# Will this change to a Trainium2 kernel pass its check?

The kernel runs 3 model parts in a row (wan, longf, mobilellm) on the 8 cores of one Trainium2 chip. It is written with Tile and Bass and kept as a source tree under src/, which a build step joins into one file. The check builds it, runs it in the instruction-level simulator with the race detector on, and compares the outputs with a reference. The source before the change passes.

## The change

~~~diff
--- /dev/null
+++ b/src/common/lines.py
@@ -0,0 +1,47 @@
+from contextlib import contextmanager
+class Line:
+    def __init__(self, engine, sem):
+        self.engine, self.sem, self.n = engine, sem, 0
+    def did(self, inst, by=1):
+        inst.then_inc(self.sem, by)
+        self.n += by
+        return self.n
+    def after(self, line, n=None):
+        self.engine.wait_ge(line.sem, line.n if n is None else n)
+class Section:
+    def __init__(self, kit):
+        nc, sem = kit.nc, kit.sems
+        self.kit, self.done, self.loaded, self.read = kit, {}, {}, {}
+        self.pe, self.dve, self.act = Line(nc.tensor, sem["pe"]), Line(nc.vector, sem["dve"]), Line(nc.scalar, sem["act"])
+        self.pool, self.sp = Line(nc.gpsimd, sem["pool"]), Line(nc.sync, sem["sp"])
+    def finish(self, line, *tensors, n=None):
+        self.done.setdefault((line.sem, line.n if n is None else n), []).extend(t[:] for t in tensors)
+    def weights(self, name):
+        stream = self.kit.stream
+        slot = stream.slot(name)
+        if slot in self.loaded:
+            self.pe.engine.wait_ge(stream.sems[slot], self.loaded[slot])
+        return stream.get(name)
+    def drop(self, name, line=None, n=None):
+        stream, line = self.kit.stream, line or self.pe
+        n = line.n if n is None else n
+        slot = stream.slot(name)
+        self.read[slot] = (line, n)
+        self.sp.after(line, n)
+        count = stream.release_into(name, self.loaded.get(slot, 0))
+        if count:
+            self.loaded[slot] = count
+    def close(self):
+        stream = self.kit.stream
+        for slot, (line, n) in self.read.items():
+            if slot not in self.loaded:
+                self.finish(line, stream.slots[slot], n=n)
+        for slot, n in self.loaded.items():
+            self.done.setdefault((stream.sems[slot], n), []).append(stream.slots[slot][:])
+@contextmanager
+def section(kit, name):
+    s = Section(kit)
+    with kit.tc.tile_critical(name=name, done=s.done):
+        yield s
+        s.close()
+
--- a/src/common/stream.py
+++ b/src/common/stream.py
@@ -14,6 +14,7 @@
         self.at = {load.name: i for i, load in enumerate(loads)}
         assert len(self.at) == len(loads)
         self.issued, self.released = 0, 0
+        self.sems = [kit.tc.alloc_semaphore(f"slot{i}") for i in range(RING_SLOTS)]
     def view(self, i):
         load = self.loads[i]
         n = 1
@@ -27,6 +28,19 @@
         for dst, src in self.loads[i].parts(self.view(i)):
             self.nc.sync.dma_start(out=dst, in_=src)
         self.issued += 1
+    def slot(self, name):
+        return self.at[name] % RING_SLOTS
+    def release_into(self, name, count):
+        assert self.at[name] == self.released, (name, self.loads[self.released].name)
+        self.released += 1
+        if self.issued >= len(self.loads):
+            return 0
+        i = self.issued
+        for dst, src in self.loads[i].parts(self.view(i)):
+            self.nc.sync.dma_start(out=dst, in_=src).then_inc(self.sems[i % RING_SLOTS], 16)
+            count += 16
+        self.issued += 1
+        return count
     def start(self):
         while self.issued < min(RING_SLOTS, len(self.loads)):
             self.issue()
--- a/src/schedule.py
+++ b/src/schedule.py
@@ -16,6 +16,7 @@
         rows = [(*r, FIRST, LAST) for r in consts.ROWS] + wan.BUFFERS + longf.BUFFERS + mobilellm.BUFFERS
         kit.sb = Arena(ctx, nc, rows, stages)
         kit.ps = kit.sb.ps
+        kit.sems = {name: tc.alloc_semaphore(name) for name in ("pe", "dve", "act", "pool", "sp")}
         kit.pid_sp = nc.sync.partition_id()
         kit.pid_act = nc.scalar.partition_id()
         kit.stream = Stream(kit, wan.loads(kit) + longf.loads(kit) + mobilellm.loads(kit))
--- a/src/wan/attention.py
+++ b/src/wan/attention.py
@@ -1,35 +1,96 @@
 from src.common.base import ACT, ALU, AX, GROUPS
+from src.common.lines import section
 from src.wan import config as C
-def unit(kit, n, h, i):
-    nc, sb = kit.nc, kit.sb
-    s = kit.pair(n % 2)
-    q = sb["q_t"][:, h, i * 128:(i + 1) * 128]
-    nc.tensor.matmul(s[:, 0:512], lhsT=q, rhs=sb["k_own"][:, h, :], start=True, stop=True)
-    nc.tensor.matmul(s[:, 512:1024], lhsT=q, rhs=sb["k_oth"][:, h, :], start=True, stop=True)
-    at = 5 * (n % 3)
-    st = sb["stat"][:, at:at + 5]
-    nc.vector.tensor_reduce(out=st[:, 0:1], in_=s, axis=AX.X, op=ALU.max, negate=True)
-    scale = sb["rstd"][:, 4 + i:5 + i]
-    nc.vector.tensor_tensor(out=st[:, 1:2], in0=st[:, 0:1], in1=scale, op=ALU.mult)
-    prob = sb["prob"][:, n % 3, :]
-    nc.scalar.activation(prob, s, ACT.Exp, scale=scale, bias=st[:, 1:2], accum_out=st[:, 2:3])
-    nc.vector.reciprocal(out=st[:, 3:4], in_=st[:, 2:3])
-    diag = sb["diag"][:, n % 3, :]
-    nc.vector.tensor_scalar(out=diag, in0=sb["ident"][:], scalar1=st[:, 3:4], scalar2=None, op0=ALU.mult)
-    t = kit.pair(2)
-    prob_t = sb["prob_t"][:, n % 3, :]
-    for b in range(8):
-        nc.tensor.matmul(t[:, b * 128:(b + 1) * 128], lhsT=prob[:, b * 128:(b + 1) * 128], rhs=diag, start=True, stop=True)
-    nc.vector.tensor_copy(prob_t[:, 0:512], t[:, 0:512])
-    nc.scalar.activation(prob_t[:, 512:1024], t[:, 512:1024], ACT.Copy)
-    o = kit.bank(6 + n % 2)[:, 0:128]
-    for b in range(8):
-        v = sb["v_own" if b < 4 else "v_oth"][:, b % 4, h * 128:(h + 1) * 128]
-        nc.tensor.matmul(o, lhsT=v, rhs=prob_t[:, b * 128:(b + 1) * 128], start=b == 0, stop=b == 7)
-    nc.vector.tensor_copy(sb["mix"][:, 2 * i:2 * i + 2, h, :], o.rearrange("p (r j) -> p r j", r=2))
+UNITS = [(h, i) for h in range(C.HEADS) for i in range(C.TILES)]
+class Pipe:
+    def __init__(self, kit, s):
+        self.kit, self.s = kit, s
+        self.scored, self.exped, self.turned, self.emptied, self.mixed, self.stored = {}, {}, {}, {}, {}, {}
+        self.topped, self.diag = {}, {}
+    def scores(self, n):
+        nc, sb, pe = self.kit.nc, self.kit.sb, self.s.pe
+        h, i = UNITS[n]
+        s = self.kit.pair(n % 2)
+        if n >= 2:
+            pe.after(self.s.act, self.exped[n - 2])
+        q = sb["q_t"][:, h, i * 128:(i + 1) * 128]
+        nc.tensor.matmul(s[:, 0:512], lhsT=q, rhs=sb["k_own"][:, h, :], start=True, stop=True)
+        self.scored[n] = pe.did(nc.tensor.matmul(s[:, 512:1024], lhsT=q, rhs=sb["k_oth"][:, h, :], start=True, stop=True))
+    def softmax(self, n):
+        nc, sb, (dve, act) = self.kit.nc, self.kit.sb, (self.s.dve, self.s.act)
+        i = UNITS[n][1]
+        s = self.kit.pair(n % 2)
+        st = sb["stat"][:, 5 * (n % 3):5 * (n % 3) + 5]
+        scale = sb["rstd"][:, 4 + i:5 + i]
+        dve.after(self.s.pe, self.scored[n])
+        dve.did(nc.vector.tensor_reduce(out=st[:, 0:1], in_=s, axis=AX.X, op=ALU.max, negate=True))
+        dve.after(dve)
+        top = dve.did(nc.vector.tensor_tensor(out=st[:, 1:2], in0=st[:, 0:1], in1=scale, op=ALU.mult))
+        act.after(dve, top)
+        if n >= 3:
+            act.after(self.s.pe, self.turned[n - 3])
+        self.exped[n] = act.did(nc.scalar.activation(sb["prob"][:, n % 3, :], s, ACT.Exp, scale=scale, bias=st[:, 1:2], accum_out=st[:, 2:3]))
+    def diagonal(self, n):
+        nc, sb, dve = self.kit.nc, self.kit.sb, self.s.dve
+        st = sb["stat"][:, 5 * (n % 3):5 * (n % 3) + 5]
+        dve.after(self.s.act, self.exped[n])
+        dve.did(nc.vector.reciprocal(out=st[:, 3:4], in_=st[:, 2:3]))
+        dve.after(dve)
+        self.diag[n] = dve.did(nc.vector.tensor_scalar(out=sb["diag"][:, n % 3, :], in0=sb["ident"][:], scalar1=st[:, 3:4], scalar2=None, op0=ALU.mult))
+    def turn(self, n):
+        nc, sb, pe = self.kit.nc, self.kit.sb, self.s.pe
+        t = self.kit.pair(2)
+        pe.after(self.s.dve, self.diag[n])
+        if n >= 1:
+            pe.after(self.s.act, self.emptied[n - 1][0])
+            pe.after(self.s.dve, self.emptied[n - 1][1])
+        for b in range(8):
+            last = nc.tensor.matmul(t[:, b * 128:(b + 1) * 128], lhsT=sb["prob"][:, n % 3, b * 128:(b + 1) * 128], rhs=sb["diag"][:, n % 3, :], start=True, stop=True)
+            if b == 3:
+                half = pe.did(last)
+        self.turned[n] = pe.did(last)
+        act, dve, out = self.s.act, self.s.dve, sb["prob_t"][:, n % 3, :]
+        if n >= 3:
+            act.after(pe, self.mixed[n - 3])
+            dve.after(pe, self.mixed[n - 3])
+        act.after(pe, half)
+        a = act.did(nc.scalar.activation(out[:, 0:512], t[:, 0:512], ACT.Copy))
+        dve.after(pe, self.turned[n])
+        self.emptied[n] = (a, dve.did(nc.vector.tensor_copy(out[:, 512:1024], t[:, 512:1024])))
+    def values(self, n):
+        nc, sb, pe, dve = self.kit.nc, self.kit.sb, self.s.pe, self.s.dve
+        h, i = UNITS[n]
+        o = self.kit.bank(6 + n % 2)[:, 0:128]
+        if n >= 2:
+            pe.after(dve, self.stored[n - 2])
+        pe.after(self.s.act, self.emptied[n][0])
+        for b in range(8):
+            if b == 4:
+                pe.after(dve, self.emptied[n][1])
+            v = sb["v_own" if b < 4 else "v_oth"][:, b % 4, h * 128:(h + 1) * 128]
+            last = nc.tensor.matmul(o, lhsT=v, rhs=sb["prob_t"][:, n % 3, b * 128:(b + 1) * 128], start=b == 0, stop=b == 7)
+        self.mixed[n] = pe.did(last)
+        dve.after(pe, self.mixed[n])
+        self.stored[n] = dve.did(nc.vector.tensor_copy(sb["mix"][:, 2 * i:2 * i + 2, h, :], o.rearrange("p (r j) -> p r j", r=2)))
 def run(kit):
-    for n in range(C.HEADS * C.TILES):
-        unit(kit, n, n // C.TILES, n % C.TILES)
+    sb = kit.sb
+    with section(kit, "wan attention") as s:
+        p = Pipe(kit, s)
+        last = len(UNITS) - 1
+        for n in range(last + 4):
+            if n <= last:
+                p.scores(n)
+            if 0 <= n - 1 <= last:
+                p.diagonal(n - 1)
+            if n <= last:
+                p.softmax(n)
+            if 0 <= n - 1 <= last:
+                p.turn(n - 1)
+            if 0 <= n - 2 <= last:
+                p.values(n - 2)
+        s.finish(s.dve, sb["mix"], sb["stat"], sb["diag"], sb["ident"], kit.ps[3])
+        s.finish(s.act, sb["prob_t"], kit.ps[0], kit.ps[1], sb["rstd"])
+        s.finish(s.pe, sb["prob"], sb["q_t"], sb["k_own"], sb["k_oth"], sb["v_own"], sb["v_oth"], kit.ps[2])
 def exchange(kit):
     sb = kit.sb
     dst, src = sb["mix_all"][:], sb["mix"][:]
~~~

## Review

The change puts the wan attention loop into a tile_critical section with manual semaphores. In which order does src/schedule.py run the stages, and what stands before and after the wan attention?

~~~text
$ cat -n src/schedule.py | sed -n '1,80p'
1	from contextlib import ExitStack
2	from src.common import consts
3	from src.common.arena import Arena
4	from src.common.base import EXP_SET, Kit
5	from src.common.exchange import collect, on_rank0
6	from src.common.stream import Stream
7	from src.longf import attention as l_attention, config as longf, enter as l_enter, rows as l_rows
8	from src.mobilellm import attention as m_attention, config as mobilellm, enter as m_enter, rows as m_rows
9	from src.wan import attention, config as wan, cross, ffn, memkv, mod, norm, proj, qkv, tokens
10	FIRST, LAST = wan.STAGES[0], mobilellm.STAGES[-1]
11	def run(tc, ins, outs):
12	    kit = Kit(tc, ins, outs)
13	    nc = kit.nc
14	    with ExitStack() as ctx:
15	        stages = wan.STAGES + longf.STAGES + mobilellm.STAGES
16	        rows = [(*r, FIRST, LAST) for r in consts.ROWS] + wan.BUFFERS + longf.BUFFERS + mobilellm.BUFFERS
17	        kit.sb = Arena(ctx, nc, rows, stages)
18	        kit.ps = kit.sb.ps
19	        kit.pid_sp = nc.sync.partition_id()
20	        kit.pid_act = nc.scalar.partition_id()
21	        kit.stream = Stream(kit, wan.loads(kit) + longf.loads(kit) + mobilellm.loads(kit))
22	        memkv.load(kit)
23	        kit.stream.start()
24	        norm.load(kit)
25	        mod.setup(kit)
26	        consts.build(kit)
27	        norm.load_rope(kit)
28	        mod.cond_t(kit)
29	        memkv.transpose(kit)
30	        memkv.keys(kit)
31	        nc.scalar.preload_act_table_set(EXP_SET)
32	        mod.first(kit)
33	        norm.normalize_tiles(kit)
34	        norm.rope_tables(kit)
35	        norm.transpose(kit)
36	        qkv.project(kit, "k", qkv.rotated(kit, 0, "g_k"), (0, 1))
37	        memkv.values(kit)
38	        qkv.project(kit, "v", lambda i, p: nc.scalar.activation(kit.sb["v_own"][:, i, :], p, wan_copy), (2, 3))
39	        qkv.project(kit, "q", qkv.rotated(kit, 1, "g_q"), (4, 5))
40	        qkv.scales(kit)
41	        memkv.share(kit)
42	        mod.rest(kit)
43	        qkv.turn(kit)
44	        tokens.load_own(nc.sync, kit.sb["x_own"], ins["wan_x"], kit.pid_sp)
45	        attention.run(kit)
46	        attention.exchange(kit)
47	        proj.output(kit)
48	        proj.cross_query(kit)
49	        cross.run(kit)
50	        proj.cross_output(kit)
51	        l_enter.setup(kit)
52	        l_enter.vectors(kit)
53	        ffn.up(kit)
54	        ffn.down(kit, 0)
55	        l_enter.hand_over(kit)
56	        ffn.down(kit, 1)
57	        collect(kit, kit.sb["y0_all"][:], kit.sb["y0"][:])
58	        on_rank0(kit, lambda engine: tokens.store_all(engine, outs[0], kit.sb["y0_all"]))
59	        nc.scalar.preload_act_table_set(EXP_SET)
60	        l_attention.qkv(kit)
61	        l_attention.attend(kit)
62	        l_attention.exchange(kit)
63	        l_rows.output(kit)
64	        m_enter.setup(kit)
65	        l_rows.up(kit)
66	        l_rows.down(kit)
67	        nc.scalar.preload_act_table_set(EXP_SET)
68	        m_enter.hand_over(kit)
69	        collect(kit, kit.sb["y1_all"][:], kit.sb["y1"][:])
70	        on_rank0(kit, lambda engine: l_rows.store(engine, kit))
71	        m_enter.fold_attention(kit)
72	        m_attention.qkv(kit)
73	        m_attention.attend(kit)
74	        m_attention.exchange(kit)
75	        m_rows.output(kit)
76	        m_enter.fold_hidden(kit)
77	        m_rows.up(kit)
78	        m_rows.down(kit)
79	        m_rows.total(kit)
80	        collect(kit, kit.sb["y2_all"][:], kit.sb["y2"][:])
~~~

src/schedule.py imports Arena from src/common/arena.py, the place of the memory rows. How does the arena place tiles, and does any tile share bytes with another over stages?

~~~text
$ cat -n src/common/arena.py | sed -n '1,39p'
1	from src.common.base import BF, F32, U8, nbytes
2	ARENA_BYTES = 206 * 1024
3	RING_SLOTS, SLOT_BYTES = 18, 6144
4	PAD = 64
5	def round_up(n):
6	    return (n + PAD - 1) // PAD * PAD
7	def plan(rows, stages, base):
8	    at = {s: i for i, s in enumerate(stages)}
9	    todo = sorted(rows, key=lambda r: (at[r[3]] - at[r[4]], -nbytes(r[1], r[2])))
10	    placed, out = [], {}
11	    for name, shape, dtype, first, last in todo:
12	        lo, hi, size = at[first], at[last], round_up(nbytes(shape, dtype))
13	        assert lo <= hi and name not in out, name
14	        taken = sorted((o, o + s) for o, s, a, b in placed if a <= hi and b >= lo)
15	        offset = 0
16	        for a, b in taken:
17	            if a - offset >= size:
18	                break
19	            offset = max(offset, b)
20	        assert offset + size <= base, f"{name}: {offset + size} bytes at {first}..{last}, of {base}"
21	        placed.append((offset, size, lo, hi))
22	        out[name] = (offset, shape, dtype)
23	    return out
24	class Arena:
25	    def __init__(self, ctx, nc, rows, stages):
26	        region = ctx.enter_context(nc.sbuf_tensor("arena", [128, ARENA_BYTES], U8))
27	        base = nc.lookup_mloc(region).addr
28	        self.ring = [
29	            nc.alloc_sbuf_tensor_at(f"ring{i}", [128, SLOT_BYTES // 2], BF, offset=base + i * SLOT_BYTES)
30	            for i in range(RING_SLOTS)
31	        ]
32	        above = base + RING_SLOTS * SLOT_BYTES
33	        self.of = {
34	            name: nc.alloc_sbuf_tensor_at(name, list(shape), dtype, offset=above + offset)
35	            for name, (offset, shape, dtype) in plan(rows, stages, ARENA_BYTES - RING_SLOTS * SLOT_BYTES).items()
36	        }
37	        self.ps = [ctx.enter_context(nc.psum_tensor(f"ps{i}", [128, 1024], F32)) for i in range(4)]
38	    def __getitem__(self, name):
39	        return self.of[name]
~~~

The changed file imports src/wan/config.py as C. Which buffers does the wan block declare, over which stages, and what are HEADS and TILES?

~~~text
$ cat -n src/wan/config.py | sed -n '1,72p'
1	from src.common.base import BF, F32, ds
2	from src.common.stream import Load, block
3	T, D, H, E, MEM, HID = 1024, 1536, 12, 128, 256, 4480
4	KT, HEADS, G, TILES = 12, 3, 384, 4
5	SCALE, EPS = 0.088388348, 1e-6
6	UP_BLOCKS = [(c, min(512, HID - c)) for c in range(0, HID, 512)]
7	HT = HID // 128
8	DOWN_BLOCKS = [(k, min(4, HT - k)) for k in range(0, HT, 4)]
9	HALF = D // 2
10	GROUPED = ("core_a", "core_b")
11	SPEC = {
12	    "wan_mem": ("hbm", None),
13	    **{f"wan_w_{n}": (None, GROUPED) for n in ("q", "k", "v", "ck", "cv")},
14	    **{f"wan_{n}": (GROUPED,) for n in ("b_q", "b_k", "b_v", "b_ck", "b_cv", "g_qn", "g_kn", "g_ckn")},
15	}
16	STAGES = ["w_mod", "w_mem", "w_ln", "w_qkv", "w_attn", "w_mix", "w_o", "w_cq", "w_cross", "w_co", "w_up", "w_down", "w_out"]
17	BUFFERS = [
18	    ("cond_rows", [12, 128], BF, "w_mod", "w_mod"), ("cond", [128, 12], BF, "w_mod", "w_attn"),
19	    ("vec_rows", [107, 128], BF, "w_mod", "w_mod"), ("vecs", [128, 107], F32, "w_mod", "w_down"),
20	    ("mod_a", [128, 4], F32, "w_mod", "w_ln"), ("mod_b", [128, 6], F32, "w_mod", "w_attn"),
21	    ("mod_a_all", [128, 8, 4], F32, "w_mod", "w_attn"), ("mod_b_all", [128, 8, 6], F32, "w_mod", "w_attn"),
22	    ("mod", [128, 72], F32, "w_mod", "w_down"),
23	    ("mem", [128, D], BF, "w_mod", "w_mem"), ("mem_t", [128, KT, 128], BF, "w_mod", "w_qkv"),
24	    ("mk", [128, G], BF, "w_mem", "w_qkv"), ("memkv", [128, 6, 128], BF, "w_mem", "w_attn"),
25	    ("memkv_all", [128, 8, 6, 128], BF, "w_mem", "w_cross"),
26	    ("brow", [128, D], BF, "w_mod", "w_down"), ("brow_g", [128, 768], BF, "w_mod", "w_qkv"),
27	    ("g_q", [128, G], BF, "w_mod", "w_qkv"), ("g_k", [128, G], BF, "w_mod", "w_qkv"), ("g_ck", [128, G], BF, "w_mod", "w_mem"),
28	    ("g_cq", [128, D], BF, "w_mod", "w_cq"),
29	    ("x_half", [128, TILES, D], BF, "w_mod", "w_ln"), ("h_t", [128, KT, 512], BF, "w_ln", "w_qkv"),
30	    ("cos", [128, TILES, 64], BF, "w_mod", "w_qkv"), ("sin", [128, TILES, 64], BF, "w_mod", "w_qkv"),
31	    ("cos2", [128, TILES, 64, 2], BF, "w_mod", "w_qkv"), ("sin2", [128, TILES, 64, 2], BF, "w_mod", "w_qkv"),
32	    ("raw", [128, 2, TILES, G], BF, "w_qkv", "w_qkv"), ("rope_a", [128, 2, G], BF, "w_qkv", "w_qkv"), ("rope_b", [128, 2, G], BF, "w_qkv", "w_qkv"),
33	    ("rot", [128, 2, TILES, G], BF, "w_qkv", "w_qkv"),
34	    ("junk", [128, 512], F32, "w_mod", "w_down"),
35	    ("ssq", [128, 8], F32, "w_qkv", "w_qkv"), ("ssq_all", [128, 8, 8], F32, "w_qkv", "w_qkv"),
36	    ("rstd", [128, 8], F32, "w_qkv", "w_attn"), ("stat", [128, 64], F32, "w_mod", "w_down"),
37	    ("diag", [128, 4, 128], BF, "w_mod", "w_cross"),
38	    ("k_own", [128, HEADS, 512], BF, "w_qkv", "w_attn"), ("k_oth", [128, HEADS, 512], BF, "w_qkv", "w_attn"),
39	    ("v_own", [128, TILES, G], BF, "w_qkv", "w_attn"), ("v_oth", [128, TILES, G], BF, "w_qkv", "w_attn"),
40	    ("q_t", [128, HEADS, 512], BF, "w_qkv", "w_attn"),
41	    ("prob", [128, 3, 1024], BF, "w_attn", "w_attn"), ("prob_t", [128, 3, 1024], BF, "w_attn", "w_attn"),
42	    ("mix", [128, 8, HEADS, 64], BF, "w_attn", "w_mix"), ("mix_all", [128, HEADS, 8, 64], BF, "w_attn", "w_o"),
43	    ("x_own", [128, D], BF, "w_attn", "w_o"), ("gate2", [128, D], BF, "w_ln", "w_o"), ("gate5", [128, D], BF, "w_ln", "w_down"),
44	    ("x1", [128, D], F32, "w_o", "w_co"), ("x1_b", [128, D], BF, "w_o", "w_o"), ("x1_t", [128, KT, 128], BF, "w_o", "w_cq"),
45	    ("q2", [128, D], BF, "w_cq", "w_cq"), ("q2_t", [128, KT, 128], BF, "w_cq", "w_cross"),
46	    ("p2", [128, H, 256], BF, "w_cross", "w_cross"), ("p2_t", [128, 2 * H, 128], BF, "w_cross", "w_cross"),
47	    ("mix2", [128, KT, 128], BF, "w_cross", "w_co"), ("x2", [128, D], F32, "w_co", "w_down"),
48	    ("x2_h", [128, D], BF, "w_co", "w_co"), ("h2_t", [128, KT, 128], BF, "w_co", "w_up"),
49	    ("hid", [128, HT, 128], BF, "w_up", "w_down"), ("y0", [128, D], BF, "w_down", "w_out"),
50	    ("y0_all", [128, 8, D], BF, "w_down", "l_o"),
51	]
52	def loads(kit):
53	    ins, pid, out = kit.ins, kit.pid_sp, []
54	    rows = lambda src, k, n: src[k * 128:(k + n) * 128].rearrange("(k p) c -> p k c", p=128)
55	    def grouped(name):
56	        w = ins[f"wan_w_{name}"]
57	        return [block(f"w_{name}{i}", rows(w, 6 * i, 6), (6, G)) for i in range(2)]
58	    w_mod = ins["wan_w_mod"]
59	    first = [block(f"w_mod_a{i}", rows(w_mod[:, ds(pid * 384, 384)], 6 * i, 6), (6, 384)) for i in range(2)]
60	    rest = [block(f"w_mod_b{i}", rows(w_mod[:, ds(pid * 768 + 3072, 768)], 4 * i, 4), (4, 768)) for i in range(3)]
61	    out += grouped("ck") + first + grouped("k") + grouped("cv") + grouped("v") + grouped("q") + rest
62	    for name in ("o", "cq", "co"):
63	        out += [block(f"w_{name}{i}", rows(ins[f"wan_w_{name}"], 2 * i, 2), (2, D)) for i in range(6)]
64	    for b, (c, n) in enumerate(UP_BLOCKS):
65	        out += [block(f"w_up{b}_{i}", rows(ins["wan_w_up"], 6 * i, 6)[:, :, c:c + n], (6, n)) for i in range(2)]
66	    for half in range(2):
67	        out += [
68	            block(f"w_down{half}_{i}", rows(ins["wan_w_down"], k, n)[:, :, half * HALF:(half + 1) * HALF], (n, HALF))
69	            for i, (k, n) in enumerate(DOWN_BLOCKS)
70	        ]
71	    assert all(isinstance(x, Load) for x in out)
72	    return out
~~~

src/wan/config.py gave HEADS 3 and TILES 4, so twelve units. The new section calls kit.pair and kit.bank: which PSUM tensor does each index of them return in src/common/base.py?

~~~text
$ cat -n src/common/base.py | sed -n '1,27p'
1	from concourse import bass, mybir
2	BF, F32, U8 = mybir.dt.bfloat16, mybir.dt.float32, mybir.dt.uint8
3	ALU, ACT, AX = mybir.AluOpType, mybir.ActivationFunctionType, mybir.AxisListType
4	PE, DVE, SCALAR, POOL, SP = (
5	    mybir.EngineType.PE, mybir.EngineType.DVE, mybir.EngineType.Activation, mybir.EngineType.Pool, mybir.EngineType.SP,
6	)
7	CORES = 8
8	GROUPS = [list(range(CORES))]
9	EXP_SET = "natural_log_exp_and_others"
10	SIZE = {BF: 2, F32: 4, U8: 1}
11	def nbytes(shape, dtype):
12	    n = SIZE[dtype]
13	    for d in shape[1:]:
14	        n *= d
15	    return n
16	class Kit:
17	    def __init__(self, tc, ins, outs):
18	        self.tc, self.nc, self.ins, self.outs = tc, tc.nc, ins, outs
19	        self.sb, self.stream, self.ranks = None, None, None
20	    def bank(self, b):
21	        return self.ps[b // 2][:, (b % 2) * 512:(b % 2) * 512 + 512]
22	    def pair(self, p):
23	        return self.ps[p][:, :]
24	    def bank16(self, b):
25	        return self.bank(b).bitcast(BF)
26	def ds(start, size):
27	    return bass.ds(start, size)
~~~

The arena tiles come from alloc_sbuf_tensor_at and not from Tile pools, so the documented rules of a critical section matter. What do the pages in docs/ say of tile_critical, and on which lines?

~~~text
$ grep -rnE 'tile_critical|critical' docs
(library or docs, not printed)
~~~

The grep in docs/ pointed to docs/trainium-docs/programming-models/02-tile.md, lines 118 to 155, for critical sections. The hazards are prob_t, finished on the ACT count although PE reads it, and the PSUM hand-over. What does done promise at entry and exit?

~~~text
$ cat -n docs/trainium-docs/programming-models/02-tile.md | sed -n '114,172p'
(library or docs, not printed)
~~~

By 02-tile.md, in a section with done, an instruction behind the section that depends on how the body used a listed tile is made by Tile to wait for that tile's value, and at the section's edges Tile orders accesses to differently named alloc_sbuf_tensor_at placements on shared bytes as if to one tensor. With prob_t on ACT, PE's values(11) and DVE's last copy stay uncovered. src/wan/config.py placed prob_t in w_attn only, so later tiles may take its bytes. Which lines of src/ name prob_t, mix_all, x1, hid or y0?

~~~text
$ grep -rnE '"(prob_t|prob|p2|p2_t|x1|x1_b|x1_t|q2|q2_t|mix2|x2|x2_h|h2_t|hid|y0|y0_all|mix_all|x_own)"' src
src/wan/proj.py:29:    wide(kit, "o", lambda k: sb["mix_all"][:, k % 3, 2 * (k // 3):2 * (k // 3) + 2, :])
src/wan/proj.py:33:        nc.vector.tensor_tensor(out=sb["x1"][:, cut], in0=sb["junk"][:], in1=sb["x_own"][:, cut], op=ALU.add)
src/wan/proj.py:34:        nc.scalar.activation(sb["x1_b"][:, cut], sb["x1"][:, cut], ACT.Copy)
src/wan/proj.py:35:    transpose12(kit, sb["x1_t"], sb["x1_b"])
src/wan/proj.py:38:    wide(kit, "cq", lambda k: sb["x1_t"][:, k, :])
src/wan/proj.py:43:        nc.vector.tensor_tensor(out=sb["q2"][:, cut], in0=kit.bank(c), in1=sb["g_cq"][:, cut], op=ALU.mult)
src/wan/proj.py:47:    transpose12(kit, sb["q2_t"], sb["q2"])
src/wan/proj.py:50:    wide(kit, "co", lambda k: sb["mix2"][:, k, :])
src/wan/proj.py:53:        nc.vector.tensor_tensor(out=sb["x2"][:, cut], in0=kit.bank(c), in1=sb["x1"][:, cut], op=ALU.add)
src/wan/proj.py:54:    mean, rstd = row_stats(kit, sb["x2"][:], sb["stat"][:, 0:21], 3, "eps6")
src/wan/proj.py:55:    normalize(kit, sb["x2_h"][:], sb["x2"][:], mean, rstd)
src/wan/proj.py:59:            nc.vector.tensor_scalar(out=sb["h2_t"][:, k, :], in0=p, scalar1=scale, scalar2=shift, op0=ALU.mult, op1=ALU.add)
src/wan/proj.py:61:            nc.scalar.activation(sb["h2_t"][:, k, :], p, ACT.Identity, scale=scale, bias=shift)
src/wan/proj.py:62:    transpose12(kit, None, sb["x2_h"], evacuate=modulate)
src/wan/cross.py:11:            nc.tensor.matmul(s[:, j * 256:(j + 1) * 256], lhsT=sb["q2_t"][:, h, :], rhs=keys, start=True, stop=True)
src/wan/cross.py:18:            nc.scalar.activation(sb["p2"][:, h, :], s[:, j * 256:(j + 1) * 256], ACT.Exp, scale=scale, bias=top[:, j:j + 1], accum_out=total[:, j:j + 1])
src/wan/cross.py:27:                nc.tensor.matmul(p[:, t * 128:(t + 1) * 128], lhsT=sb["p2"][:, h, t * 128:(t + 1) * 128], rhs=diag, start=True, stop=True)
src/wan/cross.py:28:            nc.vector.tensor_copy(sb["p2_t"][:, 2 * h:2 * h + 2, :], p[:, 0:256].rearrange("p (a b) -> p a b", a=2))
src/wan/cross.py:31:                nc.tensor.matmul(o, lhsT=sb["memkv_all"][:, 2 * (h // 3) + t, 3 + h % 3, :], rhs=sb["p2_t"][:, 2 * h + t, :], start=t == 0, stop=t == 1)
src/wan/cross.py:32:            nc.scalar.activation(sb["mix2"][:, h, :], o, ACT.Copy)
src/wan/config.py:41:    ("prob", [128, 3, 1024], BF, "w_attn", "w_attn"), ("prob_t", [128, 3, 1024], BF, "w_attn", "w_attn"),
src/wan/config.py:42:    ("mix", [128, 8, HEADS, 64], BF, "w_attn", "w_mix"), ("mix_all", [128, HEADS, 8, 64], BF, "w_attn", "w_o"),
src/wan/config.py:43:    ("x_own", [128, D], BF, "w_attn", "w_o"), ("gate2", [128, D], BF, "w_ln", "w_o"), ("gate5", [128, D], BF, "w_ln", "w_down"),
src/wan/config.py:44:    ("x1", [128, D], F32, "w_o", "w_co"), ("x1_b", [128, D], BF, "w_o", "w_o"), ("x1_t", [128, KT, 128], BF, "w_o", "w_cq"),
src/wan/config.py:45:    ("q2", [128, D], BF, "w_cq", "w_cq"), ("q2_t", [128, KT, 128], BF, "w_cq", "w_cross"),
src/wan/config.py:46:    ("p2", [128, H, 256], BF, "w_cross", "w_cross"), ("p2_t", [128, 2 * H, 128], BF, "w_cross", "w_cross"),
src/wan/config.py:47:    ("mix2", [128, KT, 128], BF, "w_cross", "w_co"), ("x2", [128, D], F32, "w_co", "w_down"),
src/wan/config.py:48:    ("x2_h", [128, D], BF, "w_co", "w_co"), ("h2_t", [128, KT, 128], BF, "w_co", "w_up"),
src/wan/config.py:49:    ("hid", [128, HT, 128], BF, "w_up", "w_down"), ("y0", [128, D], BF, "w_down", "w_out"),
src/wan/config.py:50:    ("y0_all", [128, 8, D], BF, "w_down", "l_o"),
src/wan/attention.py:14:    prob = sb["prob"][:, n % 3, :]
src/wan/attention.py:20:    prob_t = sb["prob_t"][:, n % 3, :]
src/wan/attention.py:35:    dst, src = sb["mix_all"][:], sb["mix"][:]
src/wan/ffn.py:12:                nc.tensor.matmul(p, lhsT=w[k // 6][:, k % 6, j * 128:(j + 1) * 128], rhs=sb["h2_t"][:, k, :], start=k == 0, stop=k == C.KT - 1)
src/wan/ffn.py:13:            nc.scalar.activation(sb["hid"][:, m, :], p, ACT.Gelu_apprx_tanh, bias=sb["vecs"][:, 72 + m:73 + m])
src/wan/ffn.py:26:                nc.tensor.matmul(banks[c], lhsT=sb["hid"][:, k0 + kk, :], rhs=w[:, kk, c * 384:(c + 1) * 384], start=False, stop=k0 + kk == C.HT - 1)
src/wan/ffn.py:31:        nc.vector.tensor_tensor(out=sb["y0"][:, cut], in0=sb["junk"][:, 0:384], in1=sb["x2"][:, cut], op=ALU.add)
src/schedule.py:44:        tokens.load_own(nc.sync, kit.sb["x_own"], ins["wan_x"], kit.pid_sp)
src/schedule.py:57:        collect(kit, kit.sb["y0_all"][:], kit.sb["y0"][:])
src/schedule.py:58:        on_rank0(kit, lambda engine: tokens.store_all(engine, outs[0], kit.sb["y0_all"]))
(42 lines in all)
~~~

The grep over src/ showed prob_t used in src/wan/attention.py and src/wan/config.py only. Which longf rows may land on prob_t's bytes later?

~~~text
$ cat -n src/longf/config.py | sed -n '1,40p'
1	from src.common.base import BF, F32, ds
2	from src.common.stream import Load, block
3	T, D, HID, OWN, TILES, KT = 640, 768, 3072, 80, 5, 6
4	SCALE = 0.125
5	HT = HID // 128
6	STAGES = ["l_in", "l_qkv", "l_attn", "l_o", "l_up", "l_down", "l_out"]
7	BUFFERS = [
8	    ("l_rows", [44, 128], BF, "w_up", "w_up"), ("l_vecs", [128, 44], F32, "w_up", "m_up"),
9	    ("l_brow", [128, D], BF, "w_up", "l_down"),
10	    ("l_ga", [OWN, D], BF, "w_up", "l_o"), ("l_ba", [OWN, D], BF, "w_up", "l_o"),
11	    ("l_gm", [OWN, D], BF, "w_up", "l_down"), ("l_bm", [OWN, D], BF, "w_up", "l_down"),
12	    ("l_xs", [128, KT, OWN], BF, "w_down", "l_in"), ("l_x", [128, KT, 8, OWN], BF, "w_down", "l_qkv"),
13	    ("l_res", [OWN, D], BF, "w_down", "l_o"),
14	    ("l_q", [128, T], BF, "l_qkv", "l_attn"), ("l_k", [128, T], BF, "l_qkv", "l_attn"), ("l_v", [128, TILES, 128], BF, "l_qkv", "l_attn"),
15	    ("l_stat", [128, 32], F32, "l_qkv", "m_down"), ("l_diag", [128, 3, 128], BF, "l_attn", "m_attn"),
16	    ("l_p", [128, 3, 512], BF, "l_attn", "m_attn"), ("l_pt", [128, 3, 512], BF, "l_attn", "m_attn"),
17	    ("l_mix", [128, T], BF, "l_attn", "l_o"), ("l_mix_all", [128, 8, OWN], BF, "l_attn", "l_o"),
18	    ("l_z", [OWN, D], F32, "l_o", "l_down"), ("l_x1", [OWN, D], F32, "l_o", "l_down"), ("l_x1b", [OWN, D], BF, "l_o", "l_o"),
19	    ("l_x1t", [128, KT, OWN], BF, "l_o", "l_up"), ("l_hid", [128, HT, OWN], BF, "l_up", "l_down"),
20	    ("y1", [OWN, D], BF, "l_down", "m_o"), ("y1_all", [OWN, 8, D], BF, "l_down", "m_attn"),
21	    ("l_junk", [128, D], F32, "l_o", "m_down"),
22	]
23	def loads(kit):
24	    ins, pid, out = kit.ins, kit.pid_sp, []
25	    def qkv(view):
26	        for a, name in enumerate("qkv"):
27	            w = ins[f"longf_w_{name}"]
28	            for b, at in enumerate((pid * 64, pid // 2 * 64 + 512)):
29	                yield view[:, :, a, 64 * b:64 * b + 64], w[:, ds(at, 64)].rearrange("(k p) c -> p k c", p=128)
30	    out.append(Load("l_qkv", (KT, 3, 128), qkv))
31	    def output(i):
32	        w = ins["longf_w_o"]
33	        def parts(view):
34	            yield view[0:64], w[256 * i:256 * i + 256, :].rearrange("(r p) d -> p r d", p=64)
35	            yield view[64:128, 0:4:2, :], w[512 + 128 * i:640 + 128 * i, :].rearrange("(r p) d -> p r d", p=64)
36	        return parts
37	    out += [Load(f"l_o{i}", (4, D), output(i)) for i in range(2)]
38	    out += [block(f"l_up{i}", ins["longf_w_up"][:, 512 * i:512 * i + 512].rearrange("(k p) c -> p k c", p=128), (KT, 512)) for i in range(6)]
39	    out += [block(f"l_down{i}", ins["longf_w_down"][512 * i:512 * i + 512, :].rearrange("(k p) c -> p k c", p=128), (4, D)) for i in range(6)]
40	    return out
~~~

Placement also depends on the mobilellm rows that plan() sorts with the rest: which shapes and stages do these have?

~~~text
$ cat -n src/mobilellm/config.py | sed -n '1,45p'
1	from src.common.base import BF, F32, ds
2	from src.common.stream import Load, block
3	T, D, HID, OWN, KT, FIRST = 512, 1152, 3072, 80, 9, 128
4	SCALE, EPS = 0.125, 1e-6
5	HALL = ("core_a", "core_b", "hbm")
6	SPEC = {"mobilellm_w_gate": (None, HALL), "mobilellm_w_up": (None, HALL), "mobilellm_w_down": (HALL, None)}
7	STAGES = ["m_in", "m_qkv", "m_attn", "m_o", "m_up", "m_down", "m_out"]
8	BUFFERS = [
9	    ("m_wqkv", [128, KT, 320], BF, "l_down", "m_qkv"), ("m_wffn", [128, KT, 768], BF, "m_qkv", "m_up"),
10	    ("m_cos", [128, 4, 32], BF, "l_up", "m_qkv"), ("m_sin", [128, 4, 32], BF, "l_up", "m_qkv"),
11	    ("m_cos2", [128, 4, 64], BF, "l_up", "m_qkv"), ("m_sin2", [128, 4, 64], BF, "l_up", "m_qkv"),
12	    ("m_y", [OWN, D], BF, "m_in", "m_in"), ("m_ys", [128, 6, OWN], BF, "m_in", "m_qkv"), ("m_yt", [128, 6, 8, OWN], BF, "m_in", "m_qkv"),
13	    ("m_ra", [128, 2, 256], BF, "m_qkv", "m_qkv"), ("m_rb", [128, 2, 256], BF, "m_qkv", "m_qkv"), ("m_rot", [128, 4, 6, 64], BF, "m_qkv", "m_qkv"),
14	    ("m_qa", [128, T], BF, "m_qkv", "m_attn"), ("m_qb", [64, T], BF, "m_qkv", "m_attn"), ("m_k", [128, T], BF, "m_qkv", "m_attn"),
15	    ("m_v", [128, 4, 64], BF, "m_qkv", "m_attn"),
16	    ("m_mix", [128, 2, 640], BF, "l_up", "m_o"), ("m_mix_all", [128, 2, 8, OWN], BF, "m_attn", "m_o"),
17	    ("m_x1", [OWN, D], F32, "m_o", "m_out"), ("m_h", [OWN, D], BF, "m_o", "m_o"), ("m_hs", [128, KT, OWN], BF, "m_o", "m_up"),
18	    ("m_ht", [128, KT, 8, OWN], BF, "m_o", "m_up"), ("m_sg", [128, 2, T], BF, "m_up", "m_up"), ("m_hid", [128, 3, T], BF, "m_up", "m_down"),
19	    ("m_part", [128, KT, 640], BF, "m_up", "m_down"), ("m_part_all", [128, 8, KT, OWN], BF, "m_down", "m_out"),
20	    ("y2", [OWN, D], BF, "m_out", "m_out"), ("y2_all", [OWN, 8, D], BF, "m_out", "m_out"),
21	]
22	def loads(kit):
23	    ins, group, out = kit.ins, kit.pid_sp % 6, []
24	    rows = lambda src: src.rearrange("(k p) c -> p k c", p=128)
25	    def qkv(view):
26	        yield view[:, :, 0:192], rows(ins["mobilellm_w_q"][:, ds(group * 192, 192)])
27	        yield view[:, :, 192:256], rows(ins["mobilellm_w_k"][:, ds(group * 64, 64)])
28	        yield view[:, :, 256:320], rows(ins["mobilellm_w_v"][:, ds(group * 64, 64)])
29	    out.append(Load("m_qkv", (KT, 320), qkv))
30	    def output(r):
31	        w = ins["mobilellm_w_o"]
32	        def parts(view):
33	            yield view[:, 0, :], w[192 * r:192 * r + 128, :]
34	            yield view[0:64, 1, :], w[192 * r + 128:192 * r + 192, :]
35	        return parts
36	    out += [Load(f"m_o{r}", (2, D), output(r)) for r in range(6)]
37	    def hidden(i):
38	        def parts(view):
39	            yield view[:, :, 0:384], rows(ins["mobilellm_w_gate"][384 * i:384 * i + 384, :])
40	            yield view[:, :, 384:768], rows(ins["mobilellm_w_up"][384 * i:384 * i + 384, :])
41	        return parts
42	    out += [Load(f"m_up{i}", (3, 768), hidden(i)) for i in range(3)]
43	    down = rows(ins["mobilellm_w_down"][:, :])
44	    out += [block("m_down0", down[:, 0:2, :], (2, D)), block("m_down1", down[:, 2:3, :], (1, D))]
45	    return out
~~~

src/schedule.py adds consts.ROWS from the first stage to the last, so these are placed first. Which rows and sizes does src/common/consts.py hold, ident among them?

~~~text
$ cat -n src/common/consts.py | sed -n '1,19p'
1	import numpy as np
2	from src.common.base import ALU, BF, F32, ds
3	ROWS = [
4	    ("ident", [128, 128], BF), ("ones_sq", [128, 128], BF), ("eps6", [128, 1], F32), ("eps5", [128, 1], F32),
5	    ("parity", [128, 8], F32), ("lower", [128, 128], BF), ("upper", [128, 128], BF),
6	]
7	NEG = -1e30
8	def build(kit):
9	    nc, sb = kit.nc, kit.sb
10	    nc.vector.memset(sb["ident"][:], 1.0)
11	    nc.gpsimd.affine_select(out=sb["ident"][:], in_=sb["ident"][:], pattern=[[-1, 128]], compare_op=ALU.is_equal, fill=0.0, base=0, channel_multiplier=1)
12	    nc.vector.memset(sb["ones_sq"][:], 1.0)
13	    nc.vector.memset(sb["eps6"][:], 1e-6)
14	    nc.vector.memset(sb["eps5"][:], 1e-5)
15	    for name, sign in (("lower", 1), ("upper", -1)):
16	        nc.vector.memset(sb[name][:], 0.0)
17	        nc.gpsimd.affine_select(out=sb[name][:], in_=sb[name][:], pattern=[[-sign, 128]], compare_op=ALU.is_ge, fill=NEG, base=0, channel_multiplier=sign)
18	    table = nc.inline_tensor(np.array([[1, 0] * 4, [0, 1] * 4], np.float32))
19	    nc.scalar.dma_start(out=sb["parity"][:], in_=table[ds(kit.pid_act % 2, 1), :].partition_broadcast(128))
~~~

plan() was worked through by hand: prob_t likely lands at 57792 to 63936 above the ring, overlapped later by x2 (55168 to 61312) and hid (61312 to 70272). src/schedule.py runs l_enter.setup and l_enter.vectors while the wan block is still running. Do these write tiles by DMA with no data dependence on the wan attention?

~~~text
$ cat -n src/longf/enter.py | sed -n '1,31p'
1	from src.common.base import ds
2	from src.longf import config as C
3	from src.wan.mod import gather
4	def setup(kit):
5	    nc, sb, ins = kit.nc, kit.sb, kit.ins
6	    dma, pid = nc.scalar.dma_start, kit.pid_act
7	    for row, name in enumerate(("b_q", "b_k")):
8	        for b, at in enumerate((pid * 64, pid // 2 * 64 + 512)):
9	            dma(out=sb["l_rows"][row:row + 1, 64 * b:64 * b + 64], in_=ins[f"longf_{name}"][ds(at, 64)].unsqueeze(0))
10	    for b, at in enumerate((pid * 64, pid // 2 * 64 + 512)):
11	        dma(out=sb["l_brow"][64:65, 64 * b:64 * b + 64], in_=ins["longf_b_v"][ds(at, 64)].unsqueeze(0))
12	    dma(out=sb["l_rows"][2:26, :], in_=ins["longf_b_up"][:].rearrange("(a b) -> a b", b=128))
13	    dma(out=sb["l_rows"][26:35, :], in_=ins["mobilellm_g_a"][:].rearrange("(a b) -> a b", b=128))
14	    dma(out=sb["l_rows"][35:44, :], in_=ins["mobilellm_g_m"][:].rearrange("(a b) -> a b", b=128))
15	    dma(out=sb["l_brow"][0:1, :], in_=ins["longf_b_o"][:].unsqueeze(0))
16	    dma(out=sb["l_brow"][32:33, :], in_=ins["longf_b_down"][:].unsqueeze(0))
17	    for name, src in (("l_ga", "g_a"), ("l_ba", "b_a"), ("l_gm", "g_m"), ("l_bm", "b_m")):
18	        dma(out=sb[name][:], in_=ins[f"longf_{src}"][:].partition_broadcast(C.OWN))
19	def vectors(kit):
20	    p = kit.bank16(6)[:, 0:44]
21	    kit.nc.tensor.transpose(p, kit.sb["l_rows"][:, :], kit.sb["ident"][0:44, 0:44])
22	    kit.nc.vector.tensor_copy(kit.sb["l_vecs"][:], p)
23	def hand_over(kit):
24	    nc, sb = kit.nc, kit.sb
25	    for t in range(2):
26	        nc.sync.dma_start(out=sb["l_res"][40 * t:40 * t + 40, :], in_=sb["y0"][64 * t:64 * t + 40, 0:C.D])
27	    for f in range(C.KT):
28	        p = kit.bank16(2 + f % 2)[:, 0:128]
29	        nc.tensor.transpose(p, sb["y0"][:, f * 128:(f + 1) * 128], sb["ident"][:])
30	        nc.vector.tensor_copy(sb["l_xs"][:, f, :].rearrange("p (t j) -> p t j", t=2), p.rearrange("p (t j) -> p t j", t=2)[:, :, 0:40])
31	    gather(kit, sb["l_x"][:], sb["l_xs"][:], "R p f u -> S p f R u")
~~~

The longf setup writes l_ga, l_ba, l_gm, l_bm by ACT DMAs; by the plan these land between 10624 and 21376, clear of prob_t. Closing the waits inside the body needs the rule for one engine: in turn, PE marks only the fourth and eighth matmul with an increment. Do the docs on the engines say whether an increment on a later instruction covers earlier ones of that engine?

~~~text
$ grep -rnE 'then_inc.*(earlier|previous|complete|finish|covers|accum)|(earlier|previous|complete|finish).*then_inc|(retire|complete|finish|execute)s? (strictly )?in (program )?order|strict FIFO' docs
(library or docs, not printed)
~~~

The docs answered the engine question: 01-tensor-engine.md line 405 says matmuls start and end in program order, so one increment on the last suffices. The ACT lowering of accum_out and the semaphore supply stay open, each weighed as small. Does the changed kernel pass?

## Verdict

1. The change replaces Tile's waits in the twelve wan attention units by PE, DVE and ACT counts in a tile_critical with done.
2. Inside: score pairs wait for exped[n-2], prob for turned[n-3], ps[2] for both emptied[n-1] counts, prob_t for mixed[n-3], banks 6 and 7 for stored[n-2]. diag reuse is covered through exped, stat reuse through exped and top. DVE waits for itself where it reads its own result. Each wait names an earlier traced increment, so no cycle appears. ACT reads bank 4 while PE fills bank 5. Matmuls end in order, so half is sound.
3. Exit: the other listed values follow the last use. prob_t is the exception: its ACT count does not cover PE's values(11) or DVE's last copy.
4. Worked by hand, plan() puts prob_t at 57792 to 63936 above the ring. Its next overlaps are likely x2 (55168 to 61312) and hid (61312 to 70272). x2 is written by DVE (proj.py 53), after stored[11] waited for mixed[11] on DVE. hid is written by ACT (ffn.py 13) from later PE matmuls. Both are ordered. The independent l_ga, l_ba, l_gm, l_bm and l_brow loads land between 10624 and 21376.
5. Each increment comes from one engine. Open but small: semaphore supply (23 more), accum_out lowering.
6. The weightiest risk, prob_t, likely does not fire: passes.

Forecast: passes.

## The check

~~~text
tile_stack_wan_longf_mobilellm.py: 28 modules, 1290 lines
Relative error of output 0 in the simulator: 2.543e-03
Relative error of output 1 in the simulator: 4.767e-03
Relative error of output 2 in the simulator: 5.998e-03
1 passed
~~~

## What the pass rests on

The changed kernel passed with relative errors of at most 5.998e-03, which does not say which wait carries it. By the diff some waits of the section are implied by others. Which lines of turn now let PE overwrite ps[2], and does each occur once?

~~~text
$ cat -n src/wan/attention.py | sed -n '18,97p'
18	        self.scored[n] = pe.did(nc.tensor.matmul(s[:, 512:1024], lhsT=q, rhs=sb["k_oth"][:, h, :], start=True, stop=True))
19	    def softmax(self, n):
20	        nc, sb, (dve, act) = self.kit.nc, self.kit.sb, (self.s.dve, self.s.act)
21	        i = UNITS[n][1]
22	        s = self.kit.pair(n % 2)
23	        st = sb["stat"][:, 5 * (n % 3):5 * (n % 3) + 5]
24	        scale = sb["rstd"][:, 4 + i:5 + i]
25	        dve.after(self.s.pe, self.scored[n])
26	        dve.did(nc.vector.tensor_reduce(out=st[:, 0:1], in_=s, axis=AX.X, op=ALU.max, negate=True))
27	        dve.after(dve)
28	        top = dve.did(nc.vector.tensor_tensor(out=st[:, 1:2], in0=st[:, 0:1], in1=scale, op=ALU.mult))
29	        act.after(dve, top)
30	        if n >= 3:
31	            act.after(self.s.pe, self.turned[n - 3])
32	        self.exped[n] = act.did(nc.scalar.activation(sb["prob"][:, n % 3, :], s, ACT.Exp, scale=scale, bias=st[:, 1:2], accum_out=st[:, 2:3]))
33	    def diagonal(self, n):
34	        nc, sb, dve = self.kit.nc, self.kit.sb, self.s.dve
35	        st = sb["stat"][:, 5 * (n % 3):5 * (n % 3) + 5]
36	        dve.after(self.s.act, self.exped[n])
37	        dve.did(nc.vector.reciprocal(out=st[:, 3:4], in_=st[:, 2:3]))
38	        dve.after(dve)
39	        self.diag[n] = dve.did(nc.vector.tensor_scalar(out=sb["diag"][:, n % 3, :], in0=sb["ident"][:], scalar1=st[:, 3:4], scalar2=None, op0=ALU.mult))
40	    def turn(self, n):
41	        nc, sb, pe = self.kit.nc, self.kit.sb, self.s.pe
42	        t = self.kit.pair(2)
43	        pe.after(self.s.dve, self.diag[n])
44	        if n >= 1:
45	            pe.after(self.s.act, self.emptied[n - 1][0])
46	            pe.after(self.s.dve, self.emptied[n - 1][1])
47	        for b in range(8):
48	            last = nc.tensor.matmul(t[:, b * 128:(b + 1) * 128], lhsT=sb["prob"][:, n % 3, b * 128:(b + 1) * 128], rhs=sb["diag"][:, n % 3, :], start=True, stop=True)
49	            if b == 3:
50	                half = pe.did(last)
51	        self.turned[n] = pe.did(last)
52	        act, dve, out = self.s.act, self.s.dve, sb["prob_t"][:, n % 3, :]
53	        if n >= 3:
54	            act.after(pe, self.mixed[n - 3])
55	            dve.after(pe, self.mixed[n - 3])
56	        act.after(pe, half)
57	        a = act.did(nc.scalar.activation(out[:, 0:512], t[:, 0:512], ACT.Copy))
58	        dve.after(pe, self.turned[n])
59	        self.emptied[n] = (a, dve.did(nc.vector.tensor_copy(out[:, 512:1024], t[:, 512:1024])))
60	    def values(self, n):
61	        nc, sb, pe, dve = self.kit.nc, self.kit.sb, self.s.pe, self.s.dve
62	        h, i = UNITS[n]
63	        o = self.kit.bank(6 + n % 2)[:, 0:128]
64	        if n >= 2:
65	            pe.after(dve, self.stored[n - 2])
66	        pe.after(self.s.act, self.emptied[n][0])
67	        for b in range(8):
68	            if b == 4:
69	                pe.after(dve, self.emptied[n][1])
70	            v = sb["v_own" if b < 4 else "v_oth"][:, b % 4, h * 128:(h + 1) * 128]
71	            last = nc.tensor.matmul(o, lhsT=v, rhs=sb["prob_t"][:, n % 3, b * 128:(b + 1) * 128], start=b == 0, stop=b == 7)
72	        self.mixed[n] = pe.did(last)
73	        dve.after(pe, self.mixed[n])
74	        self.stored[n] = dve.did(nc.vector.tensor_copy(sb["mix"][:, 2 * i:2 * i + 2, h, :], o.rearrange("p (r j) -> p r j", r=2)))
75	def run(kit):
76	    sb = kit.sb
77	    with section(kit, "wan attention") as s:
78	        p = Pipe(kit, s)
79	        last = len(UNITS) - 1
80	        for n in range(last + 4):
81	            if n <= last:
82	                p.scores(n)
83	            if 0 <= n - 1 <= last:
84	                p.diagonal(n - 1)
85	            if n <= last:
86	                p.softmax(n)
87	            if 0 <= n - 1 <= last:
88	                p.turn(n - 1)
89	            if 0 <= n - 2 <= last:
90	                p.values(n - 2)
91	        s.finish(s.dve, sb["mix"], sb["stat"], sb["diag"], sb["ident"], kit.ps[3])
92	        s.finish(s.act, sb["prob_t"], kit.ps[0], kit.ps[1], sb["rstd"])
93	        s.finish(s.pe, sb["prob"], sb["q_t"], sb["k_own"], sb["k_oth"], sb["v_own"], sb["v_oth"], kit.ps[2])
94	def exchange(kit):
95	    sb = kit.sb
96	    dst, src = sb["mix_all"][:], sb["mix"][:]
97	    with kit.tc.collective(replica_groups=GROUPS, shared_outs=[dst], sems=1) as cc:
~~~

src/wan/attention.py answers it: lines 45 and 46 guard ps[2], each once. Line 46 is implied, since DVE issues copy n-1 before diag n; line 45 is not, since ACT issues copy n-1 behind exp n. Does the run without line 45 show a race on ps[2]?

The wait on line 45 keeps turn(n) on PE from overwriting the first half of ps[2] while ACT still copies unit n-1 from it into prob_t (line 57). The DVE count of diag[n] shows no more than Exp of unit n finished, and ACT issues the copy of unit n-1 after that Exp. The ACT wait in values (line 66) comes after turn on PE. Without line 45 the ACT read and the PE write are unordered, so the race detector should report a RaceCondition on ps2 between ACT and PE.

~~~diff
--- a/src/wan/attention.py
+++ b/src/wan/attention.py
@@ -42,7 +42,6 @@
         t = self.kit.pair(2)
         pe.after(self.s.dve, self.diag[n])
         if n >= 1:
-            pe.after(self.s.act, self.emptied[n - 1][0])
             pe.after(self.s.dve, self.emptied[n - 1][1])
         for b in range(8):
             last = nc.tensor.matmul(t[:, b * 128:(b + 1) * 128], lhsT=sb["prob"][:, n % 3, b * 128:(b + 1) * 128], rhs=sb["diag"][:, n % 3, :], start=True, stop=True)
~~~

Data race: the build should succeed, and the run likely stops with a RaceCondition on ps2, first half, between the PE matmul of line 48 and the ACT copy of line 57.

~~~text
tile_stack_wan_longf_mobilellm.py: 28 modules, 1289 lines
E   concourse.bass_interp.WorkerRaceCondition: Worker process crashed during simulation: 1 (exit code 1), 2 (exit code 1), 3 (exit code 1), 4 (exit code 1), 6 (exit code 1), 7 (exit code 1), 8 (exit code 1)
E   Worker 1 raised bass_rust.PsumBankConflict: PSUM bank conflict (core 0): PE WRITE(ps2) and the earlier Activation READ(ps2) both use PSUM bank 4, partitions 0-31, and nothing orders them: the earlier instruction is Activation instruction #88 and engine PE is only synchronized with Activation instructions through #87. Two engines may not access one 2048-byte PSUM bank within the same 32-partition quadrant at the same time, reads included and whether or not their bytes overlap (here partitions 0-127 on Activation and 0-127 on PE): the bank is one single-ported RAM per partition and the hardware does not arbitrate. On trn2 the NEFF runs to completion and NRT reports TRAINIUM_NC_ERROR_TYPE_PSUM_COLLISION (NRT_EXEC_COMPLETED_WITH_ERR, code 1004), a colliding read can return corrupted data and a colliding Activation or DVE write is mostly dropped; measured for every pairing of a PE write, an Activation read or write and a DVE read or write in one block, clean across quadrants and across banks. Order the two with a semaphore wait, or put them on different banks. (neuron-cc's scheduler f
E   Prior Instruction I-1215 : ACT Activation wait:S[pe]>=3 out=[dt.bfloat16@timed_kernel/prob_t_215_set:[[3072, 128], [1, 512]]] in=[dt.float32@ps2_set:[[1024, 128], [1, 512]], 0, 1, 0] func=ActivationFunctionType.Copy  update:S[act]++1 layer=timed_kernel
E   Current Instruction I-1233 :  PE Matmult wait:S[dve]>=7 out=[dt.float32@ps2_set:[[1024, 128], [1, 128]]] in=[dt.bfloat16@timed_kernel/diag_131_set+128:[[512, 128], [1, 128]], dt.bfloat16@timed_kernel/prob_214_set+1024:[[3072, 128], [1, 128]]] start_tensor_calc=True stop_tensor_calc=True tile_size=(128, 128) tile_position=(0, 0)  layer=timed_kernel
E   Prior READ AP: PhysicalAccessPattern(ap=[[1024, 128], [1, 512]], offset=0, dtype=dt.float32, dynamic_ap_info=None, memref='ps2', memsetref='ps2_set', shape_register=None, bass_ap=None)
E   Current WRITE AP: PhysicalAccessPattern(ap=[[1024, 128], [1, 128]], offset=0, dtype=dt.float32, dynamic_ap_info=None, memref='ps2', memsetref='ps2_set', shape_register=None, bass_ap=None)
E   Prior Instruction Traceback:
E     File "test_sim_stack_wan_longf_mobilellm.py", line 1161, in test_tile_stack_wan_longf_mobilellm
E       _rtest()
E     File "test_sim_stack_wan_longf_mobilellm.py", line 867, in test_tile_stack_wan_longf_mobilellm
E       _ret = tile_stack_wan_longf_mobilellm_kernel(tc, ins, outs)
E     File "src/main.py:7, in tile_stack_wan_longf_mobilellm_kernel
E       schedule__run(tc, ins, outs)
E     File "src/schedule.py:46, in schedule__run
E       wan_attention__run(kit)
E     File "src/wan/attention.py:87, in wan_attention__run
E       p.turn(n - 1)
E     File "src/wan/attention.py:56, in turn
E       a = act.did(nc.scalar.activation(out[:, 0:512], t[:, 0:512], common_base__ACT.Copy))
E   Current Instruction Traceback:
E     File "test_sim_stack_wan_longf_mobilellm.py", line 1161, in test_tile_stack_wan_longf_mobilellm
E       _rtest()
E     File "test_sim_stack_wan_longf_mobilellm.py", line 867, in test_tile_stack_wan_longf_mobilellm
E       _ret = tile_stack_wan_longf_mobilellm_kernel(tc, ins, outs)
E     File "src/main.py:7, in tile_stack_wan_longf_mobilellm_kernel
E       schedule__run(tc, ins, outs)
E     File "src/schedule.py:46, in schedule__run
E       wan_attention__run(kit)
E     File "src/wan/attention.py:87, in wan_attention__run
E       p.turn(n - 1)
E     File "src/wan/attention.py:47, in turn
E       last = nc.tensor.matmul(t[:, b * 128:(b + 1) * 128], lhsT=sb["prob"][:, n % 3, b * 128:(b + 1) * 128], rhs=sb["diag"][:, n % 3, :], start=True, stop=True)
E   (The other workers' errors are in this exception's `raised`, and on stderr.)
1 failed
~~~

## Why

In src/wan/attention.py every unit turns its probabilities through ps[2]. ACT copies the first half out, and the wait on the act semaphore in turn (line 45) holds PE's next matmuls into ps[2] until that copy is done. The check passed with this line. Without it the run stopped with PsumBankConflict on bank 4: PE, which still had its dve waits, was synchronized with ACT through instruction #87, while the copy was #88. The runs do not isolate the section's other waits, nor the listing of prob_t at the ACT count.

In these runs, reuse of ps[2] by PE held where PE was ordered behind ACT's copy out of it, and failed where the order reached just the ACT instruction before that copy.

Read before the verdict: src/schedule.py:1-80, src/common/arena.py:1-39, src/wan/config.py:1-72, src/common/base.py:1-27, docs/trainium-docs/programming-models/02-tile.md:114-172, src/longf/config.py:1-40, src/mobilellm/config.py:1-45, src/common/consts.py:1-19, src/longf/enter.py:1-31.
